# Will this change to a Trainium2 kernel pass its check?

The kernel runs 3 model parts in a row (loftr, citri, dsdec) on the 8 cores of one Trainium2 chip. It is written with Tile and Bass and kept as a source tree under src/, which a build step joins into one file. The check builds it, runs it in the instruction-level simulator with the race detector on, and compares the outputs with a reference. The source before the change passes.

## The change

~~~diff
--- a/src/citri/load.py
+++ b/src/citri/load.py
@@ -3,7 +3,9 @@
     a, ins = k.a, k.ins
     up, down = (ins[f"citri_w_{v}0"].rearrange("(b p) c -> p b c", p=128) for v in ("up", "down"))
     return [*((a.wup[:, 4 * i:4 * i + 4, :], up[:, 4 * i:4 * i + 4, :], ()) for i in range(2)), (a.wdown[:], down, ((k.pe, o),)),
-            (a.wsq[:], ins["citri_w_sq0"].rearrange("(b p) c -> p b c", p=128), ()), (a.wex[:], ins["citri_w_ex0"][:, :], ())]
+            (a.wsq[:], ins["citri_w_sq0"].rearrange("(b p) c -> p b c", p=128), ())]
+def excite(k):
+    return k.a.wex[:], k.ins["citri_w_ex0"][:, :], ()
 def vectors(k):
     consts.rows(k.nc.sync, k.small.taps, k.a.vr2, [k.ins["citri_taps0"]])
     consts.rows(k.nc.sync, k.small.citri, k.a.vr2b, [k.ins["citri_" + v] for v in ("g_a0", "b_a0", "b_up0", "b_down0", "b_sq0", "b_ex0", "ls0")])
--- a/src/citri/norm.py
+++ b/src/citri/norm.py
@@ -1,7 +1,7 @@
 from src.citri import conv
 from src.citri.config import ORDER, VEC
 from src.common import consts, norms
-def run(k, n, pe, wait, filled):
+def run(k, n, pe, wait, filled, more):
     nc, a = k.nc, k.a
     for i, (engine, copy, sem) in enumerate(((nc.scalar, nc.scalar.copy, k.act), (nc.vector, nc.vector.tensor_copy, k.dve), (nc.scalar, nc.scalar.copy, k.act))):
         engine.wait_ge(k.pe, pe - 2 + i)
@@ -19,7 +19,7 @@
                      [(a.c2[:, s, :], a.c2q[:, s, :], 2 * i + 2) for i, s in enumerate(spans)])
     n = filled(n)
     n = norms.deviation(k, n, a.ones10[:], 3, 128, [(a.c2q[:, b, :], n.act - 2 + b // 3) for b in range(8)], a.eps[:, 1:2], a.rs3[:])
-    consts.warm(k, 6, 18)
+    n = more(n)
     return norms.scale(k, n, a.c2, a.rs3[:], a.h3, 128, a.vc2, [VEC["g_a"] + b for b in ORDER])
 def bias(k, n):
     k.nc.vector.wait_ge(k.act, n.act)
--- a/src/citri/pair.py
+++ b/src/citri/pair.py
@@ -1,9 +1,9 @@
 from src.common import exchange
 from src.common.sections import solo
 HALF = 16
-def norm(k):
-    with solo(k, "pair", k.a.h3[:], k.a.h3p[:]):
-        exchange.to_partner(k, ((k.mark.h3, 1),), k.a.h3p[:], k.a.h3[:], k.pair.h3, k.pair.credit)
+def norm(k, more, *tensors):
+    with solo(k, "pair", k.a.h3[:], k.a.h3p[:], *tensors):
+        exchange.to_partner(k, ((k.mark.h3, 1),), k.a.h3p[:], k.a.h3[:], k.pair.h3, k.pair.credit, more)
         k.nc.gpsimd.nop().then_inc(k.mark.pair, 1)
     k.tc.no_sync_barrier()
 def parts(k, n):
--- a/src/citri/plan.py
+++ b/src/citri/plan.py
@@ -1,8 +1,8 @@
-WUP, WDOWN, WSQ, WEX = 11, 13, 14, 15
+WUP, WDOWN, WSQ, WEX = 5, 7, 8, 15
 DENSE = (
-    "ones10 vc2 diag wup wdown wsq wex vr3 vc3 csb cs turn ub mu2 c2 c2q rs3 gb2 hid2 pat rot wkv qs qpad whose "
+    "ones10 vc2 diag wup wdown wsq vr3 vc3 csb cs turn ub mu2 c2 c2q rs3 gb2 hid2 pat qs qpad whose "
 )
 PAIR = (
-    "ident brow pat y0o gb2 h3p psend vc2 wdown wsq ysb wuk wukT wq3 lat3 lat4 latT3 latT4 "
+    "ident brow pat y0o gb2 h3p psend vc2 wdown wsq ysb wukT lat3 latT3 rot wkv wex "
 )
 
--- a/src/citri/up.py
+++ b/src/citri/up.py
@@ -4,7 +4,7 @@
 from src.common import stream
 from src.common.gemm import block, product
 from src.common.ops import AF, OP
-def run(k, n, own, free=(), between=None):
+def run(k, n, own, dve=0, free=(), between=None):
     nc, a = k.nc, k.a
     x, j, width = (a.h3, 0, 129) if own else (a.h3p, 1, 128)
     if not own:
@@ -13,7 +13,7 @@
         out = a.f32(o % 4)
         if o >= 4 or not own:
             nc.tensor.wait_ge(k.act, n.act + o - 3 if o >= 4 else free[o])
-        ready = [[(k.dve, n.dve - 7 + i), stream.landed(k, WUP + b // 4)] if own and o == 0 else [] for i, b in enumerate(ORDER)]
+        ready = [[(k.dve, dve - 7 + i), stream.landed(k, WUP + b // 4)] if own and o == 0 else [] for i, b in enumerate(ORDER)]
         product(k, out[:, 0:width], ((block(a.wup, b, o), x[:, i, 0:width], *ready[i]) for i, b in enumerate(ORDER))).then_inc(k.pe, 1)
         if own:
             at = VEC["b_up"] + o
--- a/src/common/arena.py
+++ b/src/common/arena.py
@@ -54,9 +54,9 @@
 W3B = [(f"wuv{b}", [128, 2048], BF) for b in range(4)]
 W4 = [(f"latT{b}", [128, 4, 512], BF) for b in range(3)]
 DIAG = [("diag", [128, 8, 11, 128], BF)]
-DIAGB = [("wq3", [128, 16, 384], BF), ("wo3", [128, 16, 256], BF)]
-DIAGC = [("wdown3", [128, 24, 256], BF)]
-OWN = [*((f"latT{b}", [128, 4, 512], BF) for b in range(3, 6)), ("wsq", [128, 8, 128], BF), ("wex", [128, 1024], BF), *((f"lat{b}", [128, 4, 512], BF) for b in range(6)),
+DIAGB = [*((f"latT{b}", [128, 4, 512], BF) for b in range(3, 6)), ("wo3", [128, 16, 256], BF)]
+LATE = [("wdown3", [128, 24, 256], BF)]
+OWN = [("wq3", [128, 16, 384], BF), ("wsq", [128, 8, 128], BF), ("wex", [128, 1024], BF), *((f"lat{b}", [128, 4, 512], BF) for b in range(6)),
        ("rot", [128, 6, 4, 64], BF),
        ("wkv", [128, 16, 72], BF), ("wuk", [128, 4, 2, 128], BF), ("wukT", [128, 2, 512], BF)]
 def plan():
@@ -83,8 +83,8 @@
     f = put("w4", h, W4)
     g = put("diag", f, DIAG)
     put("diagb", f, DIAGB, g - f)
-    put("diagc", f, DIAGC, 12288)
     put("own", g, OWN)
+    put("late", g, LATE, 12288)
     return spots, marks
 class Arena:
     def __init__(self, nc):
--- a/src/common/exchange.py
+++ b/src/common/exchange.py
@@ -9,7 +9,7 @@
             cc.wait_inc(recv, inc, acquire=[dst])
         return cc.last_trigger
 GATHER = dict(repeat="R p f -> S p R f")
-def to_partner(k, ready, dst, src, there, credit=None):
+def to_partner(k, ready, dst, src, there, credit=None, more=None):
     pool = k.nc.gpsimd
     for arm in pool.switch_core_id(n=CHIP_ARMS):
         other = target(arm, arm.logical % 8 ^ 1)
@@ -19,4 +19,6 @@
         pool.remote_dma(dst, src, remote_sem=there, local_sem=k.sent.pair, **other)
         if credit:
             pool.remote_sem_update(remote_sem=credit, local_sem=k.sent.pair, **other)
+        if more:
+            more(arm)
 
--- a/src/dsdec/load.py
+++ b/src/dsdec/load.py
@@ -8,15 +8,14 @@
     return k.a.wuk[:], k.ins["dsdec_w_uk"].rearrange("(b p) h e -> p b h e", p=128), ()
 def rotary(k):
     return k.a.rot[:], k.ins["dsdec_rot_past"].rearrange("b (p j) c -> p b j c", p=128), ()
-def second(k, pe):
-    return [(k.a.wq3[:], k.ins["dsdec_w_q"].rearrange("(b p) c -> p b c", p=128), ((k.pe, pe),))]
+def queries(k):
+    return k.a.wq3[:], k.ins["dsdec_w_q"].rearrange("(b p) c -> p b c", p=128), ()
 def latent(k):
     k.nc.sync.dma_start(out=k.a.wkv[:], in_=k.ins["dsdec_w_kv"].rearrange("(b p) c -> p b c", p=128)).then_inc(k.small.latent, 16)
-def third(k, pe):
-    first, *rest = (values(k, b) for b in range(4))
-    return [(*first[:2], ((k.pe, pe),)), *rest, (k.a.wo3[:], k.ins["dsdec_w_o"].rearrange("(b p) c -> p b c", p=128), ())]
+def third(k):
+    return [*(cache(k, b) for b in range(4, 6)), *(values(k, b) for b in range(4))]
 def fourth(k):
-    return [columns_of(k, k.a.wgate, "gate"), columns_of(k, k.a.wupg, "up")]
+    return [(k.a.wo3[:], k.ins["dsdec_w_o"].rearrange("(b p) c -> p b c", p=128), ()), columns_of(k, k.a.wgate, "gate"), columns_of(k, k.a.wupg, "up")]
 def sixth(k):
     w = k.ins["dsdec_w_down"].rearrange("(r i) c -> i r c", r=8)
     t = k.a.wdown3[:].rearrange("p (r o) c -> p r o c", o=3)
--- a/src/dsdec/plan.py
+++ b/src/dsdec/plan.py
@@ -1,10 +1,10 @@
-LAT, WUK, ROT, WQ, WUV, WO, WGATE, WUP, WDOWN = (2, 3, 6, 7, 8, 9), 10, 16, 17, 18, 22, 23, 24, 25
+LAT, WUK, WQ, ROT, WUV, WO, WGATE, WUP, WDOWN = (4, 10, 11, 13, 16, 17), 9, 12, 14, 18, 22, 23, 24, 25
 GATE = (
-    "ident eps e2r sq sqb vc2 gl wex x3f x3 x3q xg vc3 r3 r3c ones10 wq3 wkv qn qr turn wukT rot rotT lat5 latT5 wuv0 wuv1 wuv2 wuv3 wo3 wdown hid2 precv yT y0o y1T "
+    "ident eps e2r sq sqb vc2 gl wex x3f x3 x3q xg vc3 r3 r3c ones10 wq3 wkv qn qr turn wukT rot rotT lat4 lat5 latT4 latT5 wuv0 wuv1 wuv2 wuv3 wdown hid2 precv yT y0o y1T "
 )
 ATTEND = (
     "ones5 ident eps qall qpad kvall latn lsq newg lrs vc3 krt turn latT0 latT1 latT2 latT3 latT4 latT5 rotT newT P smx sown snew dg PT whose pn PTn lat0 lat1 lat2 lat3 lat4 lat5 ctxT wuv0 wuv1 wuv2 "
-    "wuv3 wgate wupg fall "
+    "wuv3 wo3 wgate wupg fall "
 )
 PROJECT = (
     "ones5 wo3 mixall "
--- a/src/loftr/plan.py
+++ b/src/loftr/plan.py
@@ -1,9 +1,9 @@
-WQ, WO, WMUP, WMDOWN = 0, 1, 4, 5
+WQ, WO, WMUP, WMDOWN = range(4)
 STATE = (
     "ident ones5 ones10 ones11 e0 eps edge x vr1 vr1b brow vc1 xh st1 mv1 rs1 hT neg ek kk vv qT sn sd wk wv wq wo vr2 vr2b vc2 gl vr3 "
     "csb "
 )
 DENSE = (
-    "ident e0 eps edge lat0 lat1 lat2 lat3 lat4 lat5 latT0 latT1 latT2 sall sn sd qT neg mixT x brow wo x1b ones5 mu1 c1 c1q rs2 h2 gb1 vc1 wmup hid1 wmdown y0c y0o "
+    "ident e0 eps edge lat0 lat1 lat2 latT0 latT1 latT2 wuk wq3 sall sn sd qT neg mixT x brow wo x1b ones5 mu1 c1 c1q rs2 h2 gb1 vc1 wmup hid1 wmdown y0c y0o "
 )
 
--- a/src/schedule.py
+++ b/src/schedule.py
@@ -50,30 +50,31 @@
         n = norm2.bias(k, n)
         n = conv.diagonals(k, n, range(8))
         n = down.begin(k, n)
-        stream.run(k, plan3.LAT[0], [load3.cache(k, b) for b in range(2)])
-        stream.run(k, plan1.WMUP, load.weights(k, "w_mup", "w_mdown"))
-        stream.run(k, plan3.LAT[2], [*(load3.cache(k, b) for b in range(2, 6)), load3.keys(k)])
-        n = cache.latents(k, n, 0, ((1, 6, 0),))
-        consts.warm(k, 5, 16)
+        stream.run(k, plan1.WMUP, [*load.weights(k, "w_mup", "w_mdown"), load3.cache(k, 0)])
+        consts.warm(k, 5, 30)
         n = state.total(k, n)
         n = query.mix(k, n)
         n = o = oproj.run(k, n)
-        n = mlp.norm(k, n, *between(k, 1, (3, 4, 0, 0)))
+        n = mlp.norm(k, n, *between(k, 0, (3, 4, 0, 0)))
         n = mlp.up(k, n)
         n = vectors.turn(k, n)
         n = mlp.down(k, n)
         stream.run(k, plan2.WUP, load2.second(k, o.pe))
-        stream.run(k, plan3.ROT, [load3.rotary(k)])
+        stream.run(k, plan3.WUK, [load3.keys(k), *(load3.cache(k, b) for b in range(1, 3)), load3.queries(k)])
         down.bias(k)
-        load3.latent(k)
         n, ready = conv.edges(k, n)
         n = conv.run(k, n, ready, lambda n: out.copy(k, out.turn(k, n), n.pe + 1, k.mark.y0r))
         c = n.pe
         n = vectors.blank(k, n)
-        n = norm2.run(k, n, c, *between(k, 2, (4, 5, 0, 0)))
+        pe, banks = [], ((6, 7, 0, 0),)
+        def more(n):
+            pe.append(n.pe)
+            return cache.turned(k, n, 2, banks)
+        n = norm2.run(k, n, c, *between(k, 1, (4, 5, 0, 0)), more)
         k.nc.vector.wait_ge(k.dve, n.dve)
         k.nc.vector.nop().then_inc(k.mark.h3, 1)
-        n = u = up.run(k, n, True)
+        n, d = cache.copied(k, n, 2, banks, pe[0]), n.dve
+        n = u = up.run(k, n, True, d)
         close(k, n, "dense")
     k.tc.no_sync_barrier()
     return n, [u.act - 3 + b for b in range(4)]
@@ -81,10 +82,12 @@
     with section(k, "pair", "0123", plan2.PAIR, ("gate", 3, "e2s hid2 wup wgate psend", "4567")):
         n = vectors.pad(k, n, k.a.wgate)
         n = cache.keys(k, n, 4)
-        n = cache.latents(k, n, 3, ((6, 7, 0), (5, 4, 0)))
+        n = cache.latents(k, n, 3, ((6, 7, 0),))
         before = n.act
-        stream.run(k, plan3.WQ, load3.second(k, n.pe + 1))
-        n = up.run(k, n, False, free, down.rows(k, n, before))
+        stream.behind(k, 2)
+        stream.run(k, plan3.LAT[3], [load3.cache(k, 3), load3.rotary(k), load2.excite(k)])
+        load3.latent(k)
+        n = up.run(k, n, False, free=free, between=down.rows(k, n, before))
         n = n._replace(pe=n.pe + 1)
         n = gate.sums(k, n, k.mark.gate)
         m, act = n, n.act
@@ -96,7 +99,8 @@
 def third(k, n):
     a = k.a
     with section(k, "gate", "01234567", plan3.GATE, ("kvs", 1, "kvs"), ("qs", 2, "qs y1r")):
-        stream.run(k, plan3.WUV, load3.third(k, n.pe + 1))
+        stream.behind(k, 3)
+        stream.run(k, plan3.LAT[4], load3.third(k))
         n = down.own(k, n, range(6))
         consts.warm(k, 5, 16)
         n = gate.excite(k, n)
@@ -110,15 +114,15 @@
         k.nc.tensor.wait_ge(k.mark.qs, 2)
         n = g = down.gated(k, n, h.act)
         n = cache.rotary(k, n, (1, 2, 3))
-        n = cache.latents(k, n, 5, ((4, 0, 0),))
+        n = cache.latents(k, n, 4, ((4, 0, 0), (5, 7, 0)))
         n = out2.turn(k, n, g.dve, k.mark.y1r)
         consts.warm(k, 5, 30)
         close(k, n, "gate")
     return n
 def fourth(k, n):
     with section(k, "attend", "0123456", plan3.ATTEND, ("mixs", 1, "mixs")):
-        stream.behind(k, 2)
-        stream.run(k, plan3.WGATE, load3.fourth(k))
+        stream.behind(k, 4)
+        stream.run(k, plan3.WO, load3.fourth(k))
         t = latent.turn(k, n)
         n = p = scores.pack(k, t)
         n = final.blank(k, n)
@@ -155,17 +159,18 @@
     state.gather(k)
     stream.release(k)
     n, free = second(k, n)
-    pair.norm(k)
+    pair.norm(k, lambda arm: rows.arm_sends(k, arm, out.places(k, k.y0), k.far.y0, k.sent.y0), k.y0[:, :], a.y0r[:])
+    stream.release(k)
     n = half(k, n, free)
     gate.gather(k)
-    k.tc.no_sync_barrier()
+    stream.release(k)
     pair.parts(k, n)
     got = []
     query3.scatter(k, lambda: got.append(third(k, n)))
     (n,) = got
     stream.release(k)
-    with solo(k, "rows1", k.y0[:, :], k.y1[:, :], a.y0r[:], a.y1r[:]):
-        rows.send(k, (out.places(k, k.y0), k.far.y0, k.sent.y0, ()), (out2.places(k, k.y1), k.far.y1, k.sent.y1, ((k.mark.y1r, 1),)))
+    with solo(k, "rows1", k.y1[:, :], a.y1r[:]):
+        rows.send(k, (out2.places(k, k.y1), k.far.y1, k.sent.y1, ((k.mark.y1r, 1),)))
         k.nc.gpsimd.nop().then_inc(k.mark.rows1, 1)
     k.tc.no_sync_barrier()
     n = fourth(k, n)
@@ -185,7 +190,7 @@
     oproj3.gather_o(k)
     stream.release(k)
     with section(k, "mlp", "2356", plan3.MLP, ("hid3", 1, "hid3")):
-        stream.behind(k, 3)
+        stream.behind(k, 5)
         stream.run(k, plan3.WDOWN, load3.sixth(k))
         n = mlp3.norm(k, n)
         n = mlp3.gate(k, n, k.mark.hid3)
~~~

## Review

The diff moves several tiles in src/common/arena.py: wq3 goes from the diag overlay to own, latT3 to latT5 come into the diag overlay, and wdown3 is placed over own. Which tiles do the regions hold, and which of them share bytes?

~~~text
$ cat -n src/common/arena.py | sed -n '1,80p'
1	from src.common.ops import BF, F32
2	BASE, END = 16640, 229344
3	BANKS = 8
4	def lay(base, *items):
5	    out = {}
6	    for name, shape, dtype in items:
7	        size = 4 if dtype == F32 else 2
8	        for n in shape[1:]:
9	            size *= n
10	        out[name] = (base, shape, dtype)
11	        base += -(-size // 32) * 32
12	    return out, base
13	CONST = [
14	    ("ident", [128, 128], BF), ("ones5", [128, 128], BF), ("ones10", [128, 128], BF), ("ones11", [128, 128], BF),
15	    ("e0", [128, 182], BF), ("edge", [128, 4], F32), ("eps", [128, 4], F32), ("brow", [128, 4, 512], BF),
16	    ("vr1", [8, 128], BF), ("vr1b", [20, 128], BF), ("vc1", [128, 28], F32), ("vr2", [88, 128], BF), ("vr2b", [57, 128], BF), ("vc2", [128, 145], F32),
17	    ("vr3", [36, 128], BF), ("vc3", [128, 36], F32), ("turn", [64, 64], BF),
18	    ("whose", [96, 2, 6], BF), ("cs", [64, 2], F32), ("csb", [64, 2], BF),
19	]
20	ACT1 = [
21	    ("x", [128, 2, 512], BF), ("xh", [128, 2, 512], BF), ("st1", [128, 2, 6], F32), ("mv1", [128, 2, 2], F32), ("rs1", [128, 2], F32),
22	    ("hT", [128, 4, 182], BF), ("neg", [128, 2, 512], F32), ("ek", [128, 2, 512], BF), ("kk", [128, 2, 512], BF), ("vv", [128, 2, 4, 129], BF),
23	    ("ssend", [128, 4, 65], BF), ("sall", [128, 8, 260], BF), ("sn", [128, 4, 128], BF), ("sd", [128, 4, 128], BF),
24	    ("qT", [128, 4, 182], BF), ("mixT", [128, 4, 182], BF), ("x1b", [128, 4, 182], BF), ("c1", [128, 4, 182], BF), ("c1q", [128, 4, 182], BF),
25	    ("mu1", [128, 182], F32), ("rs2", [128, 182], F32), ("h2", [128, 4, 183], BF), ("gb1", [128, 8], F32), ("hid1", [128, 8, 182], BF),
26	]
27	KEEP = [("y0c", [128, 4, 182], BF), ("y0o", [128, 4, 128], BF), ("y0r", [128, 2, 512], BF)]
28	ACT2 = [
29	    ("ub", [128, 8, 128], BF), ("c2", [128, 8, 128], BF), ("c2q", [128, 8, 128], BF), ("mu2", [128, 128], F32), ("rs3", [128, 128], F32),
30	    ("h3", [128, 8, 129], BF), ("gb2", [128, 8], F32), ("h3p", [128, 8, 129], BF),
31	    ("hid2", [128, 8, 2, 132], BF), ("pat", [128, 14], BF), ("precv", [128, 8, 128], BF), ("yT", [128, 8, 128], BF), ("ysb", [128, 8], BF),
32	    ("e2s", [128, 121], BF), ("e2r", [128, 8, 121], BF), ("sq", [128, 4], F32), ("sqb", [128, 1], BF), ("gl", [128, 3, 8], F32),
33	    ("y1T", [128, 8, 128], BF), ("y1r", [128, 1024], BF),
34	]
35	ACT3 = [
36	    ("x3f", [128, 8, 48], F32), ("x3", [128, 8, 48], BF), ("x3q", [128, 8, 48], BF), ("xg", [128, 16, 48], BF), ("r3", [128, 48], F32), ("r3c", [48, 1], F32),
37	    ("qn", [128, 2, 48], BF), ("qr", [64, 2, 48], BF), ("qs", [128, 8, 10, 6], BF), ("qall", [128, 8, 10, 6], BF), ("qpad", [128, 5, 6, 32], BF),
38	    ("kvs", [48, 72], BF), ("kvall", [6, 8, 72], BF), ("latn", [6, 512], BF), ("lsq", [128, 24], BF), ("newg", [128, 4, 6], F32), ("lrs", [128, 6], F32), ("krt", [64, 6], BF),
39	    ("newT", [128, 5, 6], BF), ("P", [96, 2, 512], BF), ("smx", [96, 2, 6], F32), ("sown", [96, 2, 3], F32), ("snew", [96, 2], F32), ("dg", [96, 2, 96], BF), ("PT", [128, 2, 4, 96], BF), ("pn", [96, 2, 6], BF), ("PTn", [6, 2, 96], BF), ("ctxT", [128, 4, 96], BF),
40	    ("y2T", [128, 16, 48], BF), *((f"y2r{q}", [48, 512], BF) for q in range(4)), ("rotT", [64, 6, 512], BF),
41	]
42	PSEND = [("psend", [128, 8, 128], BF)]
43	ACT3B = [
44	    ("mixs", [128, 16, 6], BF), ("mixall", [128, 8, 96], BF), ("os", [128, 2, 48], BF), ("oall", [128, 8, 96], BF),
45	    ("xn", [128, 16, 48], F32), ("xnq", [128, 16, 48], BF), ("xg2", [128, 16, 48], BF), ("r4", [128, 48], F32),
46	    ("gt", [128, 3, 48], F32), ("tt", [128, 3, 48], F32), ("ut", [128, 3, 48], F32), ("hid3", [128, 3, 48], BF), ("fs", [128, 96], BF),
47	]
48	W1 = [("wk", [128, 4, 512], BF), ("wv", [128, 4, 512], BF), ("wq", [128, 4, 512], BF), ("wo", [128, 4, 512], BF)]
49	W1B = [("wdown", [128, 8, 1024], BF)]
50	W1C = [("wupg", [128, 16, 384], BF)]
51	W2 = [("wmup", [128, 4, 1024], BF), ("wmdown", [128, 8, 512], BF)]
52	W2B = [("wgate", [128, 16, 384], BF), ("hidall", [128, 8, 144], BF), ("fall", [128, 8, 96], BF)]
53	W3 = [("wup", [128, 8, 1024], BF)]
54	W3B = [(f"wuv{b}", [128, 2048], BF) for b in range(4)]
55	W4 = [(f"latT{b}", [128, 4, 512], BF) for b in range(3)]
56	DIAG = [("diag", [128, 8, 11, 128], BF)]
57	DIAGB = [("wq3", [128, 16, 384], BF), ("wo3", [128, 16, 256], BF)]
58	DIAGC = [("wdown3", [128, 24, 256], BF)]
59	OWN = [*((f"latT{b}", [128, 4, 512], BF) for b in range(3, 6)), ("wsq", [128, 8, 128], BF), ("wex", [128, 1024], BF), *((f"lat{b}", [128, 4, 512], BF) for b in range(6)),
60	       ("rot", [128, 6, 4, 64], BF),
61	       ("wkv", [128, 16, 72], BF), ("wuk", [128, 4, 2, 128], BF), ("wukT", [128, 2, 512], BF)]
62	def plan():
63	    spots, marks = {}, {}
64	    def put(mark, base, items, room=None):
65	        got, end = lay(base, *items)
66	        assert room is None or end <= base + room, (mark, end - base, room)
67	        spots.update(got)
68	        marks[mark] = end
69	        return end
70	    a = put("const", BASE, CONST)
71	    b = max(put("act1", a, ACT1), put("act3", a, ACT3))
72	    c = put("keep", b, KEEP)
73	    d = put("act2", c, ACT2)
74	    put("psend", spots["c2"][0], PSEND, 2048)
75	    put("act3b", c, ACT3B, 12832)
76	    e = put("w1", d, W1)
77	    put("w1b", d, W1B, e - d)
78	    put("w1c", d, W1C, e - d)
79	    f = put("w2", e, W2)
80	    put("w2b", e, W2B, f - e)
~~~

Those lines show the old diag overlay, wq3 and wo3; the diff makes it latT3 to latT5 plus wo3. wuv0 to wuv3 lie where wup lies if W3 and W3B are put at one base. The diff drops the semaphore wait that load3.third gave. Which functions does src/common/stream.py define?

~~~text
$ grep -rnE 'stream\.(behind|release|run|landed|[a-z]+)\(|^def |k\.[a-z]+\.(wait_ge|then_inc)|behind' src/common/stream.py
2:def run(k, first, loads):
10:def landed(k, i):
12:def wait(engine, k, i):
14:def release(k):
18:def behind(k, i):
~~~

The grep showed five functions in src/common/stream.py: run, landed, wait, release and behind, between lines 2 and 18. The hunks in src/schedule.py replace semaphore waits by stream.behind. What does each function increment, wait for and order?

~~~text
$ cat -n src/common/stream.py | sed -n '1,30p'
1	from src.common.kernel import RING
2	def run(k, first, loads):
3	    sp = k.nc.sync
4	    for i, (out, src, credits) in enumerate(loads, first):
5	        if i >= RING:
6	            sp.wait_ge(k.ring[i % RING], 16 * (i // RING))
7	        for sem, value in credits:
8	            sp.wait_ge(sem, value)
9	        sp.dma_start(out=out, in_=src).then_inc(k.ring[i % RING], 16)
10	def landed(k, i):
11	    return k.ring[i % RING], 16 * (i // RING + 1)
12	def wait(engine, k, i):
13	    engine.wait_ge(*landed(k, i))
14	def release(k):
15	    k.tc.no_sync_barrier()
16	    k.nc.gpsimd.nop().then_inc(k.go, 1)
17	    k.tc.no_sync_barrier()
18	def behind(k, i):
19	    k.nc.sync.wait_ge(k.go, i)
~~~

The hunks of src/schedule.py change the arguments of pair.norm and where release and behind stand. Which order do the sections and loads of the unchanged schedule have?

~~~text
$ cat -n src/schedule.py | sed -n '14,93p'
14	from src.dsdec import plan as plan3
15	from src.dsdec import query as query3
16	from src.loftr import kv, load, mlp, norm, oproj, out, query, state
17	from src.loftr import plan as plan1
18	def first(k):
19	    with section(k, "state", "01234567", plan1.STATE, ("state", 4, "ssend")):
20	        load.start(k)
21	        n = consts.fixed(k, START)
22	        k.nc.tensor.wait_ge(k.dve, 1)
23	        consts.warm(k, 3, 60)
24	        n, ready = norm.run(k, n)
25	        n = p = kv.project(k, n, ready)
26	        consts.warm(k, 5, 12)
27	        n = kv.counts(k, n)
28	        n = kv.activate(k, n, p.pe)
29	        n = kv.state(k, n, k.mark.state)
30	        n = query.project(k, n)
31	        n = load2.taps(k, n)
32	        n = load2.columns(k, n)
33	        n = load.columns(k, n)
34	        n = consts.means(k, n)
35	        n = state.blank(k, n)
36	        close(k, n, "state")
37	    return n
38	def between(k, b, bank):
39	    before = []
40	    def wait(n):
41	        before.append(n.pe)
42	        return cache.turned(k, n, b, (bank,))
43	    return wait, lambda n: cache.copied(k, n, b, (bank,), before[0], alone=True)
44	def second(k, n):
45	    a = k.a
46	    with section(k, "dense", "0123", plan1.DENSE + plan2.DENSE, ("h3", 1, "wuk", "4567"), ("y0r", 3, "y0r h3")):
47	        stream.behind(k, 1)
48	        n = vectors.columns(k, n)
49	        n = mlp.bias(k, n)
50	        n = norm2.bias(k, n)
51	        n = conv.diagonals(k, n, range(8))
52	        n = down.begin(k, n)
53	        stream.run(k, plan3.LAT[0], [load3.cache(k, b) for b in range(2)])
54	        stream.run(k, plan1.WMUP, load.weights(k, "w_mup", "w_mdown"))
55	        stream.run(k, plan3.LAT[2], [*(load3.cache(k, b) for b in range(2, 6)), load3.keys(k)])
56	        n = cache.latents(k, n, 0, ((1, 6, 0),))
57	        consts.warm(k, 5, 16)
58	        n = state.total(k, n)
59	        n = query.mix(k, n)
60	        n = o = oproj.run(k, n)
61	        n = mlp.norm(k, n, *between(k, 1, (3, 4, 0, 0)))
62	        n = mlp.up(k, n)
63	        n = vectors.turn(k, n)
64	        n = mlp.down(k, n)
65	        stream.run(k, plan2.WUP, load2.second(k, o.pe))
66	        stream.run(k, plan3.ROT, [load3.rotary(k)])
67	        down.bias(k)
68	        load3.latent(k)
69	        n, ready = conv.edges(k, n)
70	        n = conv.run(k, n, ready, lambda n: out.copy(k, out.turn(k, n), n.pe + 1, k.mark.y0r))
71	        c = n.pe
72	        n = vectors.blank(k, n)
73	        n = norm2.run(k, n, c, *between(k, 2, (4, 5, 0, 0)))
74	        k.nc.vector.wait_ge(k.dve, n.dve)
75	        k.nc.vector.nop().then_inc(k.mark.h3, 1)
76	        n = u = up.run(k, n, True)
77	        close(k, n, "dense")
78	    k.tc.no_sync_barrier()
79	    return n, [u.act - 3 + b for b in range(4)]
80	def half(k, n, free):
81	    with section(k, "pair", "0123", plan2.PAIR, ("gate", 3, "e2s hid2 wup wgate psend", "4567")):
82	        n = vectors.pad(k, n, k.a.wgate)
83	        n = cache.keys(k, n, 4)
84	        n = cache.latents(k, n, 3, ((6, 7, 0), (5, 4, 0)))
85	        before = n.act
86	        stream.run(k, plan3.WQ, load3.second(k, n.pe + 1))
87	        n = up.run(k, n, False, free, down.rows(k, n, before))
88	        n = n._replace(pe=n.pe + 1)
89	        n = gate.sums(k, n, k.mark.gate)
90	        m, act = n, n.act
91	        n = down.partial(k, n, range(1), act)
92	        n = gate.squeeze(k, n, k.mark.gate)
93	        n = down.partial(k, n, range(1, 8), act)
~~~

The lines show that stream.behind waits on k.go, that stream.release raises it by one between two barriers, and that second() opens a section naming h3, wuk, y0r and marks. Where are section, solo, close and RING defined, and who uses k.mark.y0r, k.mark.h3, k.mark.rows1, k.y0 and y0r?

~~~text
$ grep -rnE 'y0r|mark\.h3|arm_sends|rows1|k\.y0|RING|far\.y0|sent\.(y0|pair)|def (solo|section|close|send|places)|go\b|credit' src
src/citri/out.py:10:def places(k, every):
src/citri/pair.py:6:        exchange.to_partner(k, ((k.mark.h3, 1),), k.a.h3p[:], k.a.h3[:], k.pair.h3, k.pair.credit)
src/citri/pair.py:11:        exchange.to_partner(k, ((k.pair.credit, HALF), (k.act, n.act)), k.a.precv[:], k.a.psend[:], k.pair.parts)
src/schedule.py:46:    with section(k, "dense", "0123", plan1.DENSE + plan2.DENSE, ("h3", 1, "wuk", "4567"), ("y0r", 3, "y0r h3")):
src/schedule.py:70:        n = conv.run(k, n, ready, lambda n: out.copy(k, out.turn(k, n), n.pe + 1, k.mark.y0r))
src/schedule.py:75:        k.nc.vector.nop().then_inc(k.mark.h3, 1)
src/schedule.py:167:    with solo(k, "rows1", k.y0[:, :], k.y1[:, :], a.y0r[:], a.y1r[:]):
src/schedule.py:168:        rows.send(k, (out.places(k, k.y0), k.far.y0, k.sent.y0, ()), (out2.places(k, k.y1), k.far.y1, k.sent.y1, ((k.mark.y1r, 1),)))
src/schedule.py:169:        k.nc.gpsimd.nop().then_inc(k.mark.rows1, 1)
src/schedule.py:172:    with solo(k, "y0", k.y0[:, :], a.y0r[:]):
src/schedule.py:173:        rows.keep(k, out.places(k, k.y0), k.own.y0)
src/schedule.py:174:        rows.landed(k, k.y0, k.far.y0, 3, (k.own.y0, 48), k.mark.y0)
src/schedule.py:175:    rows.store(k, k.y0[:, :], k.outs[0][:, :])
src/schedule.py:199:        k.nc.gpsimd.wait_ge(k.sent.pair, 48)
src/common/arena.py:27:KEEP = [("y0c", [128, 4, 182], BF), ("y0o", [128, 4, 128], BF), ("y0r", [128, 2, 512], BF)]
src/common/sections.py:2:def section(k, name, banks, names, *ready):
src/common/sections.py:5:def solo(k, mark, *tensors):
src/common/sections.py:7:def close(k, n, name):
src/common/stream.py:1:from src.common.kernel import RING
src/common/stream.py:4:    for i, (out, src, credits) in enumerate(loads, first):
src/common/stream.py:5:        if i >= RING:
src/common/stream.py:6:            sp.wait_ge(k.ring[i % RING], 16 * (i // RING))
src/common/stream.py:7:        for sem, value in credits:
src/common/stream.py:9:        sp.dma_start(out=out, in_=src).then_inc(k.ring[i % RING], 16)
src/common/stream.py:11:    return k.ring[i % RING], 16 * (i // RING + 1)
src/common/stream.py:16:    k.nc.gpsimd.nop().then_inc(k.go, 1)
src/common/stream.py:19:    k.nc.sync.wait_ge(k.go, i)
src/common/rows.py:8:def arm_sends(k, arm, places, far, sent, ready=()):
src/common/rows.py:16:def send(k, *what, ends=()):
src/common/rows.py:19:            arm_sends(k, arm, *one)
src/common/exchange.py:12:def to_partner(k, ready, dst, src, there, credit=None):
src/common/exchange.py:19:        pool.remote_dma(dst, src, remote_sem=there, local_sem=k.sent.pair, **other)
src/common/exchange.py:20:        if credit:
src/common/exchange.py:21:            pool.remote_sem_update(remote_sem=credit, local_sem=k.sent.pair, **other)
src/common/kernel.py:7:RING = 8
src/common/kernel.py:10:MARKS = "state gate kvs qs mixs os hid3 pair y0 y0r y1r h3 parts rows1 y1 out0 out1 out2 out3"
src/common/kernel.py:19:        self.ring = [tc.alloc_semaphore(f"ring{i}") for i in range(RING)]
src/common/kernel.py:20:        self.go = tc.alloc_semaphore("go")
src/common/kernel.py:23:        self.pair = sems("pair", "credit h3 parts", fresh=True)
src/loftr/out.py:13:        k.nc.vector.tensor_copy(k.a.y0r[row:row + m, min(i, 1), :], k.a.bf(bank)[:m, at:at + 512]).then_inc(mark, 1)
(45 lines in all)
~~~

src/citri/pair.py imports solo from src/common/sections.py, and second() passes ("h3", 1, "wuk", "4567") and ("y0r", 3, "y0r h3") to section. Which tiles and banks do these arguments name?

~~~text
$ cat -n src/common/sections.py | sed -n '1,70p'
1	CLOSERS = 4
2	def section(k, name, banks, names, *ready):
3	    done = {(getattr(k.fin, name), CLOSERS): k.a.pick(names, banks)} | {(getattr(k.mark, m), value): k.a.pick(*what) for m, value, *what in ready}
4	    return k.tc.tile_critical(name=name, done=done)
5	def solo(k, mark, *tensors):
6	    return k.tc.tile_critical(name=mark, done={(getattr(k.mark, mark), 1): list(tensors)})
7	def close(k, n, name):
8	    for engine, sem, count in ((k.nc.tensor, k.pe, n.pe), (k.nc.scalar, k.act, n.act), (k.nc.vector, k.dve, n.dve), (k.nc.gpsimd, k.pool, n.pool)):
9	        engine.wait_ge(sem, count)
10	        engine.nop().then_inc(getattr(k.fin, name), 1)
~~~

The done argument in section pairs a semaphore count with tensors, and ("h3", 1, "wuk", "4567") lists wuk and banks 4 to 7 under mark h3 at count 1. Hazards: cache.copied for block 2 now follows that mark on banks 6 and 7; latents in third adds banks 5 and 7; wuk leaves the pair list; the pe credit of wuv is gone; y0 is sent early. What do turned, copied and latents in src/dsdec/cache.py wait for?

~~~text
$ cat -n src/dsdec/cache.py | sed -n '1,60p'
1	from src.common import stream
2	from src.dsdec.plan import LAT, ROT, WUK
3	from src.common import transposes
4	def keys(k, n, bank):
5	    nc, a = k.nc, k.a
6	    stream.wait(nc.tensor, k, WUK)
7	    transposes.turn(k, bank, ((a.wuk[:, c, h, :], h * 512 + c * 128) for h in range(2) for c in range(4))).then_inc(k.pe, 1)
8	    nc.vector.wait_ge(k.pe, n.pe + 1)
9	    nc.vector.tensor_copy(a.wukT[:].rearrange("p h c -> p (h c)"), a.bf(bank)).then_inc(k.dve, 1)
10	    return n._replace(pe=n.pe + 1, dve=n.dve + 1)
11	def turned(k, n, first, banks):
12	    for i, (*pair, act, dve) in enumerate(banks):
13	        for h in range(2):
14	            k.nc.tensor.wait_ge(*((k.dve, dve) if h else (k.act, act)))
15	            if h == 0:
16	                stream.wait(k.nc.tensor, k, LAT[first + i])
17	            cols = [slice(128 * (2 * h + c), 128 * (2 * h + c) + 128) for c in range(2)]
18	            transposes.turn(k, pair[h], ((k.a.lat[first + i][:, j, cols[c]], c * 512 + j * 128) for c in range(2) for j in range(4))).then_inc(k.pe, 1)
19	    return n._replace(pe=n.pe + 2 * len(banks))
20	def copied(k, n, first, banks, pe, alone=False):
21	    nc = k.nc
22	    act, dve = (nc.scalar, nc.scalar.copy, k.act), (nc.vector, nc.vector.tensor_copy, k.dve)
23	    for i, (*pair, _, _) in enumerate(banks):
24	        for h, (engine, copy, sem) in enumerate((dve if alone else act, dve)):
25	            engine.wait_ge(k.pe, pe + 2 * i + h + 1)
26	            copy(k.a.latT[first + i][:, 2 * h:2 * h + 2, :].rearrange("p c s -> p (c s)"), k.a.bf(pair[h])).then_inc(sem, 1)
27	    m = len(banks)
28	    return n._replace(act=n.act + (0 if alone else m), dve=n.dve + (2 * m if alone else m))
29	def latents(k, n, first, banks):
30	    banks = [(x, y, n.act + left, n.dve + left) for x, y, left in banks]
31	    return copied(k, turned(k, n, first, banks), first, banks, n.pe)
32	def rotary(k, n, banks):
33	    nc, a = k.nc, k.a
34	    stream.wait(nc.tensor, k, ROT)
35	    for i in range(3):
36	        bank = a.bf(banks[i])
37	        transposes.turn(k, banks[i], ((a.rot[:, 2 * i + b, j, :], b * 512 + j * 128) for b in range(2) for j in range(4))).then_inc(k.pe, 1)
38	        engine, copy, sem = ((nc.scalar, nc.scalar.copy, k.act) if i == 1 else (nc.vector, nc.vector.tensor_copy, k.dve))
39	        engine.wait_ge(k.pe, n.pe + i + 1)
40	        copy(a.rotT[:, 2 * i:2 * i + 2, :].rearrange("p b s -> p (b s)"), bank[0:64, :]).then_inc(sem, 1)
41	    return n._replace(pe=n.pe + 3, act=n.act + 1, dve=n.dve + 2)
~~~

Latents makes TensorE wait for the entry counts n.act and n.dve, while turned with (6, 7, 0, 0) waits for counts of zero, so nothing there guards banks 6 and 7; copied reads them later. The removed cache.latents of block 0 also took that wait away. Which banks do src/citri's functions write and read, and after which TensorE waits?

~~~text
$ grep -rnE '\.(f32|bf)\(|turn\(|warm\(|tensor\.wait_ge|bank' src/citri
src/citri/down.py:18:    out = [a.f32(BANK)[:, o * W:o * W + W] for o in range(8)]
src/citri/down.py:20:        nc.tensor.wait_ge(k.act, act + i + 1)
src/citri/down.py:27:            nc.tensor.wait_ge(k.small.bdown, 16)
src/citri/down.py:28:            nc.tensor.wait_ge(k.act, act)
src/citri/down.py:40:        out = a.f32(o % 4)[:, 0:128]
src/citri/down.py:42:            nc.tensor.wait_ge(k.act, act + o - 3)
src/citri/down.py:50:        ins = product(k, k.a.f32(6 + o // 4)[:, o % 4 * 128:o % 4 * 128 + 128], ((block(k.a.wdown, i, o), k.a.hid2[:, i, 0, 0:128]) for i in range(8)))
src/citri/down.py:58:        k.nc.scalar.mul(k.a.yT[:, o, :], k.a.f32(6 + o // 4)[:, o % 4 * 128:o % 4 * 128 + 128], k.a.gl[:, 2, o:o + 1]).then_inc(k.act, 1)
src/citri/norm.py:11:    consts.warm(k, 2, 8)
src/citri/norm.py:12:    nc.tensor.wait_ge(k.act, n.act)
src/citri/norm.py:13:    nc.tensor.wait_ge(k.dve, n.dve)
src/citri/norm.py:16:    consts.warm(k, 6, 6)
src/citri/norm.py:22:    consts.warm(k, 6, 18)
src/citri/gate.py:10:    y = a.f32(BANK)[:, 0:8 * W].rearrange("p (b j c) -> p b j c", b=8, j=2)
src/citri/gate.py:21:    nc.tensor.wait_ge(k.dve, n.dve)
src/citri/gate.py:22:    out = a.f32(4)[:, 0:1]
src/citri/gate.py:39:    nc.tensor.wait_ge(k.act, n.act + 1)
src/citri/gate.py:41:        ins = nc.tensor.matmul(a.f32(4)[:, o:o + 1], a.wex[:, o * 128:o * 128 + 128], a.sqb[:], start=True, stop=True)
src/citri/gate.py:44:    nc.vector.tensor_tensor(a.gl[:, 1, :], a.f32(4)[:, 0:8], a.vc2[:, VEC["b_ex"]:VEC["b_ex"] + 8], OP.add).then_inc(k.dve, 1)
src/citri/conv.py:28:            nc.tensor.wait_ge(sem, value)
src/citri/conv.py:29:        out = a.f32(BANKS[s // 3])[:, (s % 3) * CONV_N:(s % 3 + 1) * CONV_N]
src/citri/conv.py:39:    bank = a.f32(BANKS[i])[:, 0:m * CONV_N].rearrange("p (b c) -> p b c", b=m)
src/citri/conv.py:41:        out.append((bank[:, :, first:first + n], slice(3 * i, 3 * i + m), slice(at, at + n), m))
src/citri/up.py:11:        nc.tensor.wait_ge(k.pair.h3, HALF)
src/citri/up.py:13:        out = a.f32(o % 4)
src/citri/up.py:15:            nc.tensor.wait_ge(k.act, n.act + o - 3 if o >= 4 else free[o])
src/citri/load.py:11:    k.nc.tensor.wait_ge(k.small.taps, 16)
src/citri/load.py:12:    k.nc.tensor.wait_ge(k.act, n.act)
src/citri/load.py:13:    k.nc.tensor.wait_ge(k.dve, n.dve)
src/citri/load.py:14:    return consts.turn(k, n, k.a.vr2, 88, 7, k.a.vc2[:, 0:88])
src/citri/load.py:16:    k.nc.tensor.wait_ge(k.small.citri, 112)
src/citri/load.py:17:    n = consts.turn(k, n, k.a.vr2b, 49, 2, k.a.vc2[:, 88:137])
src/citri/out.py:1:def turn(k, n, dve, mark):
src/citri/out.py:4:        nc.tensor.wait_ge(k.dve, dve - 1 + b // 4)
src/citri/out.py:5:        ins = nc.tensor.transpose(a.bf(6)[:, b * 128:b * 128 + 128], a.y1T[:, b, :], a.ident[:])
src/citri/out.py:8:    nc.scalar.copy(a.y1r[:], a.bf(6)).then_inc(mark, 1)
~~~

src/citri/out.py lines 1 to 8 transpose into bank 6 and scalar copies that to y1r; TensorE's wait there is on k.dve. third() then runs consts.warm(k, 5, 30), while the new latents call transposes into bank 5. Where is consts.warm defined, and with which arguments?

~~~text
$ grep -rnE 'def warm|def turn|warm\(|warm|\.matmul\(a\.|def means' src/common
src/common/consts.py:18:def means(k, n):
src/common/consts.py:22:def warm(k, bank, count):
src/common/consts.py:41:def turn(k, n, rows, count, bank, out):
src/common/transposes.py:1:def turn(k, bank, pieces):
~~~

The order on bank 5 also depends on what stands between latents and warm on TensorE. The grep of src/citri gave only parts of src/citri/out.py. What does turn wait for on TensorE, and which engine copies bank 6, in lines 1 to 9?

~~~text
$ cat -n src/citri/out.py | sed -n '1,20p'
1	def turn(k, n, dve, mark):
2	    nc, a = k.nc, k.a
3	    for b in range(8):
4	        nc.tensor.wait_ge(k.dve, dve - 1 + b // 4)
5	        ins = nc.tensor.transpose(a.bf(6)[:, b * 128:b * 128 + 128], a.y1T[:, b, :], a.ident[:])
6	    ins.then_inc(k.pe, 1)
7	    nc.scalar.wait_ge(k.pe, n.pe + 1)
8	    nc.scalar.copy(a.y1r[:], a.bf(6)).then_inc(mark, 1)
9	    return n._replace(pe=n.pe + 1)
10	def places(k, every):
11	    return [[(every[96 + 116 * r:212 + 116 * r, :], k.a.y1r[0:116, :]), (every[12 * r:12 * r + 12, :], k.a.y1r[116:128, :])] for r in range(8)]
~~~

The grep answered that warm is defined at src/common/consts.py line 22 with the arguments bank and count, but did not show its body; src/citri/out.py line 4 makes TensorE wait on k.dve before it writes bank 6, and ScalarE copies that bank after a wait on k.pe (lines 7 and 8). Does warm write the named bank on TensorE without a wait?

~~~text
$ cat -n src/common/consts.py | sed -n '14,56p'
14	    nc.gpsimd.memset(a.ident[:], 0.0).then_inc(k.pool, 1)
15	    nc.gpsimd.wait_ge(k.pool, n.pool + 1)
16	    nc.gpsimd.affine_select(out=a.ident[:], in_=a.ident[:], compare_op=OP.not_equal, fill=1.0, base=0, pattern=[[-1, 128]], channel_multiplier=1).then_inc(k.pool, 1)
17	    return n._replace(dve=n.dve + 8, pool=n.pool + 2)
18	def means(k, n):
19	    for t, v in ((k.a.ones10[:], 1 / 1024), (k.a.ones11[:], 1 / 2048)):
20	        k.nc.vector.memset(t, v).then_inc(k.dve, 1)
21	    return n._replace(dve=n.dve + 2)
22	def warm(k, bank, count):
23	    for i in range(count):
24	        k.nc.tensor.matmul(k.a.f32(bank)[:, 0:128], k.a.ones5[:], k.a.ones5[:], start=True, stop=True)
25	def edges(k, engine, pid):
26	    table = np.ones((8, 128, 4), np.float32)
27	    own = np.zeros(256, np.float32)
28	    for first, count, before, after in ROWS:
29	        own[first + before:first + count - after] = 1
30	    table[:, :, 0], table[:, :, 1] = own[:128], own[128:]
31	    table[0, :, 2] = 0
32	    table[7, :, 3] = 0
33	    masks = k.nc.inline_tensor(table, name="masks")
34	    engine.dma_start(out=k.a.edge[:], in_=masks[bass.ds(pid, 1), :, :].rearrange("o p f -> (o p) f")).then_inc(k.small.edge, 16)
35	def rows(engine, sem, tile, vectors):
36	    at = 0
37	    for v in vectors:
38	        flat = v.rearrange("(r c) -> r c", c=128) if len(v.shape) == 1 else v.rearrange("j (b c) -> (j b) c", c=128)
39	        engine.dma_start(out=tile[at:at + flat.shape[0], :], in_=flat).then_inc(sem, 16)
40	        at += flat.shape[0]
41	def turn(k, n, rows, count, bank, out):
42	    nc, a = k.nc, k.a
43	    transposes.turn(k, bank, ((rows[0:count, :], 0),)).then_inc(k.pe, 1)
44	    nc.scalar.wait_ge(k.pe, n.pe + 1)
45	    nc.scalar.activation(out=out, in_=a.bf(bank)[:, 0:count], func=AF.Copy).then_inc(k.act, 1)
46	    return n._replace(pe=n.pe + 1, act=n.act + 1)
~~~

Lines 22 to 24 answer that warm writes columns 0 to 127 of its bank with no wait, so bank 5 in third() is open against ScalarE's copy. A refusal could come first: wuk now stands in the dense list and in the h3 list. What does the library say of the done argument of tile_critical and of a tensor named twice or unnamed?

~~~text
$ grep -rnE 'tile_critical|\bdone\b.*(tensor|tile|sem|twice|listed|for )|(assert|raise).*\b(done|critical)\b' lib/concourse
(library or docs, not printed)
~~~

The last lines did not show the rule for done, so whether wuk in two lists is refused stays open. The bank-5 hazard in third() rests on lines that were read. Does the check report a race there?

## Verdict

1. The change moves cache block 4 into third(), beside block 5: cache.latents(k, n, 4, ((4, 0, 0), (5, 7, 0))). Before, latents turned block 5 alone there, on banks 4 and 0, and left bank 5 unused.
2. src/dsdec/cache.py lines 14 to 18 let TensorE wait for the entry counts and transpose into bank 5 (h = 0). Lines 24 to 26 make ScalarE copy bank 5 into latT5 after k.pe rises.
3. The code after it is unchanged: out2.turn, then consts.warm(k, 5, 30). src/citri/out.py line 4 waits on k.dve at counts from g.dve, taken before rotary and latents; line 5 writes bank 6. src/common/consts.py lines 22 to 24 then write bank 5, columns 0 to 127, with no wait.
4. Nothing that was read makes TensorE wait for ScalarE's copy of bank 5. Warm can overwrite bank 5 while it is read: this weighs most and should fire as a data race.
5. Bank 7: ScalarE's reads (src/citri/down.py line 58) likely fall under the n.act wait of latents.
6. Overlays: wdown3 fills exactly wq3's 12288 bytes (24*256*2 and 16*384*2); stream.behind(5) likely orders it.
7. Open, weighed lower: wuk in two done lists and absent from PAIR; the zero waits on banks 6 and 7 in norm2; y0's earlier send; the wuv loads behind gate.gather.

Forecast: data race.

## The check

~~~text
tile_stack_loftr_citri_dsdec.py: 49 modules, 1654 lines
E   concourse.bass_interp.WorkerRaceCondition: Worker process crashed during simulation: 1 (exit code 1), 2 (exit code 1), 3 (exit code 1), 4 (exit code 1), 5 (exit code 1), 6 (exit code 1), 7 (exit code 1), 8 (exit code 1)
E   Worker 1 raised bass_rust.PsumBankConflict: PSUM bank conflict (core 0): PE WRITE(bank5) and the earlier Activation READ(bank5) both use PSUM bank 5, partitions 0-31, and nothing orders them: the earlier instruction is Activation instruction #108 and engine PE is only synchronized with Activation instructions through #106. Two engines may not access one 2048-byte PSUM bank within the same 32-partition quadrant at the same time, reads included and whether or not their bytes overlap (here partitions 0-127 on Activation and 0-127 on PE): the bank is one single-ported RAM per partition and the hardware does not arbitrate. On trn2 the NEFF runs to completion and NRT reports TRAINIUM_NC_ERROR_TYPE_PSUM_COLLISION (NRT_EXEC_COMPLETED_WITH_ERR, code 1004), a colliding read can return corrupted data and a colliding Activation or DVE write is mostly dropped; measured for every pairing of a PE write, an Activation read or write and a DVE read or write in one block, clean across quadrants and across banks. Order the two with a semaphore wait, or put them on different banks. (neuron-cc's sched
E   Prior Instruction I-3569 : ACT TensorCopy wait:S[at_pe]>=91 out=[dt.bfloat16@timed_kernel/latT5_231_set:[[2048, 128], [1, 1024]]] in=[dt.bfloat16@bank5_set:[[1024, 128], [1, 1024]]]  update:S[at_act]++1 layer=timed_kernel
E   Current Instruction I-3590 :  PE Matmult out=[dt.float32@bank5_set:[[512, 128], [1, 128]]] in=[dt.bfloat16@timed_kernel/ones5_95_set:[[128, 128], [1, 128]], dt.bfloat16@timed_kernel/ones5_95_set:[[128, 128], [1, 128]]] start_tensor_calc=True stop_tensor_calc=True tile_size=(128, 128) tile_position=(0, 0)  layer=timed_kernel
E   Prior READ AP: PhysicalAccessPattern(ap=[[1024, 128], [1, 1024]], offset=0, dtype=dt.bfloat16, dynamic_ap_info=None, memref='bank5', memsetref='bank5_set', shape_register=None, bass_ap=None)
E   Current WRITE AP: PhysicalAccessPattern(ap=[[512, 128], [1, 128]], offset=0, dtype=dt.float32, dynamic_ap_info=None, memref='bank5', memsetref='bank5_set', shape_register=None, bass_ap=None)
E   Prior Instruction Traceback:
E     File "test_sim_stack_loftr_citri_dsdec.py", line 1161, in test_tile_stack_loftr_citri_dsdec
E       _rtest()
E     File "test_sim_stack_loftr_citri_dsdec.py", line 867, in test_tile_stack_loftr_citri_dsdec
E       _ret = tile_stack_loftr_citri_dsdec_kernel(tc, ins, outs)
E     File "src/main.py:9, in tile_stack_loftr_citri_dsdec_kernel
E       schedule__run(common_kernel__Kernel(tc, ins, outs))
E     File "src/schedule.py:169, in schedule__run
E       dsdec_query__scatter(k, lambda: got.append(schedule__third(k, n)))
E     File "src/dsdec/query.py:61, in dsdec_query__scatter
E       common_exchange__broadcast(k.tc, (k.a.kvall[:], k.a.kvs[:], dict(rearrange="R (S b) c -> S b R c")),
E     File "src/common/exchange.py:6, in common_exchange__broadcast
E       before()
E     File "src/schedule.py:169, in <lambda>
E       dsdec_query__scatter(k, lambda: got.append(schedule__third(k, n)))
E     File "src/schedule.py:117, in schedule__third
E       n = dsdec_cache__latents(k, n, 4, ((4, 0, 0), (5, 7, 0)))
E     File "src/dsdec/cache.py:31, in dsdec_cache__latents
E       return dsdec_cache__copied(k, dsdec_cache__turned(k, n, first, banks), first, banks, n.pe)
E     File "src/dsdec/cache.py:26, in dsdec_cache__copied
E       copy(k.a.latT[first + i][:, 2 * h:2 * h + 2, :].rearrange("p c s -> p (c s)"), k.a.bf(pair[h])).then_inc(sem, 1)
E   Current Instruction Traceback:
E     File "test_sim_stack_loftr_citri_dsdec.py", line 1161, in test_tile_stack_loftr_citri_dsdec
E       _rtest()
E     File "test_sim_stack_loftr_citri_dsdec.py", line 867, in test_tile_stack_loftr_citri_dsdec
E       _ret = tile_stack_loftr_citri_dsdec_kernel(tc, ins, outs)
E     File "src/main.py:9, in tile_stack_loftr_citri_dsdec_kernel
E       schedule__run(common_kernel__Kernel(tc, ins, outs))
E     File "src/schedule.py:169, in schedule__run
E       dsdec_query__scatter(k, lambda: got.append(schedule__third(k, n)))
E     File "src/dsdec/query.py:61, in dsdec_query__scatter
E       common_exchange__broadcast(k.tc, (k.a.kvall[:], k.a.kvs[:], dict(rearrange="R (S b) c -> S b R c")),
E     File "src/common/exchange.py:6, in common_exchange__broadcast
E       before()
...
E       common_consts__warm(k, 5, 30)
E     File "src/common/consts.py:24, in common_consts__warm
E       k.nc.tensor.matmul(k.a.f32(bank)[:, 0:128], k.a.ones5[:], k.a.ones5[:], start=True, stop=True)
E   (The other workers' errors are in this exception's `raised`, and on stderr.)
1 failed
~~~

## Finding the cause

The output answered yes: the check names PE's write of bank 5 in consts.warm against the Activation read of bank 5 into latT5. Rotary's banks 1 to 3 are read before the wait in latents, so warm can use bank 1. Does the check pass when the warm-up of third() writes bank 1?

The message names a PE Matmult writing bank 5 (consts.warm, src/common/consts.py line 24) and the earlier ACT TensorCopy of bank 5 into latT5 (src/dsdec/cache.py line 26), with PE synchronized with Activation through instruction 106 and the copy at 108. The change made third() call cache.latents(k, n, 4, ((4, 0, 0), (5, 7, 0))), so block 5 now goes through bank 5. PE transposes into banks 4, 0, 5 and 7, then into bank 6 in out2.turn, whose waits on k.dve use the older g.dve, and then runs consts.warm(k, 5, 30), which has no wait. The second bank pair in that latents line set the conflict off. The copies of rotary's banks 1, 2 and 3 stand before the n.act and n.dve waits that latents makes on PE.

~~~diff
--- a/src/schedule.py
+++ b/src/schedule.py
@@ -116,7 +116,7 @@
         n = cache.rotary(k, n, (1, 2, 3))
         n = cache.latents(k, n, 4, ((4, 0, 0), (5, 7, 0)))
         n = out2.turn(k, n, g.dve, k.mark.y1r)
-        consts.warm(k, 5, 30)
+        consts.warm(k, 1, 30)
         close(k, n, "gate")
     return n
 def fourth(k, n):
~~~

The bank-5 conflict should go away, because the warm-up no longer writes bank 5; bank 1 is free for it, because PE waits in latents for the copies of banks 1 to 3 before the warm-up writes bank 1. The check likely passes; hazards left open before, such as wuk's lists and the zero waits on banks 6 and 7, could still show.

~~~text
tile_stack_loftr_citri_dsdec.py: 49 modules, 1654 lines
Relative error of output 0 in the simulator: 2.717e-03
Relative error of output 1 in the simulator: 4.004e-03
Relative error of output 2 in the simulator: 4.576e-03
1 passed
~~~

## Why

The change makes third() in src/schedule.py call cache.latents with the bank pairs (4, 0) and (5, 7). In src/dsdec/cache.py, TensorE transposes half of lat5 into bank 5, and ScalarE copies that bank into latT5 after a wait on k.pe. TensorE then runs out2.turn, which waits on k.dve up to g.dve, a count taken before latents, and consts.warm(k, 5, 30), which writes bank 5 without a wait. The check reported PsumBankConflict on bank 5: TensorE was synchronized with Activation through instruction 106, and the copy was 108. Changing only that warm-up's bank from 5 to 1 made the check pass. In third(), this wait-free warm-up failed on a bank that the preceding latents call gave to a ScalarE copy.

Read before the verdict: src/common/arena.py:1-80, src/common/stream.py:1-30, src/schedule.py:14-93, src/common/sections.py:1-70, src/dsdec/cache.py:1-60, src/citri/out.py:1-20, src/common/consts.py:14-56.
